# Will this change to a Trainium2 kernel pass its check?

The kernel runs 3 model parts in a row (electra, cnx2, lstm) on the 8 cores of one Trainium2 chip. It is written with Tile and Bass and kept as a source tree under src/, which a build step joins into one file. The check builds it, runs it in the instruction-level simulator with the race detector on, and compares the outputs with a reference. The source before the change passes.

## The change

~~~diff
--- a/src/cnx2/conv.py
+++ b/src/cnx2/conv.py
@@ -34,9 +34,8 @@
     norms.stats(k, rows, OWN, EPS, st, mv)
     norms.apply_halves(k, [n[:, :HALF], n[:, HALF:]], rows, OWN, mv)
     norms.turned(k, (2, 3), n, 4, OWN, COLS[b].cols(k, "g"), COLS[b].cols(k, "b"), hT)
-def run(k, b, port, loads):
+def run(k, b, port):
     banks = conv(k, b)
-    loads(k.stream.gate())
     spin(k, 4, 12)
     norm(k, b, banks)
     port.gather(k.sb(f"c{b}_hT")[:], "R p t c -> S p R t c")
--- a/src/cnx2/output.py
+++ b/src/cnx2/output.py
@@ -1,4 +1,3 @@
-from src.common.fill import fill
 from src.common.matmul import copy
 from src.common.types import BF16, P
 from src.cnx2.config import CT, D, OWN
@@ -7,10 +6,11 @@
     for t in range(CT):
         k.nc.tensor.transpose(ps[:OWN, t * P : (t + 1) * P], k.sb("c_yT")[:, t, :], k.sb("ident")[:, :])
     copy(k, k.sb("c_y")[:, 0, :], ps[:OWN, :], act=True)
-def clear(k, gate):
-    fill(k, k.sb("c_y"), k.sb("c_y")[:, 1:, :], gate)
+def clear(k):
+    k.nc.gpsimd.memset(k.sb("c_y")[:, 1:, :], 0.0)
 def send(k):
     y = k.sb("c_y")
-    k.exchange.to_rank0(lambda r: y[:] if r is None else y[:, r, :], y[:, 0, :])
+    with k.exchange.open_rank0(lambda r: y[:] if r is None else y[:, r, :]) as send:
+        send(y[:, 0, :])
     k.nc.sync.dma_start(out=k.outs[1][:, :].rearrange("(r p) n -> p r n", p=OWN), in_=y[:])
 
--- a/src/cnx2/plan.py
+++ b/src/cnx2/plan.py
@@ -5,7 +5,7 @@
 from src.common.types import BF16, CORES, F32, P
 from src.cnx2.config import BLOCKS, CT, D, FM, FS, HALO, OWN, T, TAPS, WIDE
 COLS = [
-    Columns(f"c{b}", dict(taps=TAPS * CT, g=CT, b=CT, b_down=CT, ls=CT, b_up=FM, grn=FM), "begin", "e_proj", f"c{b}_sum")
+    Columns(f"c{b}", dict(taps=TAPS * CT, g=CT, b=CT, b_down=CT, ls=CT, b_up=FM, grn=FM), "begin", "c0_conv", f"c{b}_sum")
     for b in range(BLOCKS)
 ]
 def block_spans(b):
@@ -35,7 +35,7 @@
 SPANS = [
     Span("c_mask", (P, WIDE), F32, "begin", "c0_sum"),
     Span("c_yT", (P, CT, OWN), BF16, "c1_sum", "l_recur"),
-    Span("c_y", (OWN, CORES, D), BF16, "c1_conv", "l_recur"),
+    Span("c_y", (OWN, CORES, D), BF16, "begin", "l_recur"),
     *block_spans(0),
     *block_spans(1),
 ]
--- a/src/common/exchange.py
+++ b/src/common/exchange.py
@@ -20,21 +20,24 @@
     def open(self, dst, stream=None):
         with self.k.tc.collective(replica_groups=GROUP, shared_outs=[dst], sems=1, stream=stream) as c:
             yield Port(c, dst)
-    def to_rank0(self, dst, src, stream="out"):
-        whole = dst(None)
-        with self.k.tc.collective(replica_groups=GROUP, shared_outs=[whole], sems=1, stream=stream) as c:
-            for arm in self.k.tc.SwitchCoreId([mybir.EngineType.Pool], n=ARMS):
-                rank = arm.logical % CORES
-                if rank:
-                    to = peer(arm, rank)
-                    c.remote_dma(
-                        dst(rank), src, remote_sem=c.sems[0],
-                        pid=to.peer_pid, routing_id=to.peer_routing_id, dma_engine_mask=to.peer_dma_mask,
-                    )
-                else:
-                    c.wait_entry_barrier(synchronizes=[whole])
-                    queues = sum(peer(arm, r, sender=r).peer_dma_mask.bit_count() for r in range(1, CORES))
-                    c.wait_inc(c.sems[0], queues, acquire=[whole])
+    @contextmanager
+    def open_rank0(self, dst, stream="out"):
+        whole, tc = dst(None), self.k.tc
+        with tc.collective(replica_groups=GROUP, shared_outs=[whole], sems=1, stream=stream) as c:
+            def send(src):
+                for arm in tc.SwitchCoreId([mybir.EngineType.Pool], n=ARMS):
+                    rank = arm.logical % CORES
+                    if rank:
+                        to = peer(arm, rank)
+                        c.remote_dma(
+                            dst(rank), src, remote_sem=c.sems[0],
+                            pid=to.peer_pid, routing_id=to.peer_routing_id, dma_engine_mask=to.peer_dma_mask,
+                        )
+                    else:
+                        c.wait_entry_barrier(synchronizes=[whole])
+                        queues = sum(peer(arm, r, sender=r).peer_dma_mask.bit_count() for r in range(1, CORES))
+                        c.wait_inc(c.sems[0], queues, acquire=[whole])
+            yield send
 def peer(arm, xor, sender=0):
     return get_cc_xor_peer_info(arm.logical ^ sender, xor, node_id_4=arm.node_id_4)
 
--- a/src/common/fill.py
+++ /dev/null
@@ -1,6 +0,0 @@
-def fill(k, tile, part, gate):
-    zeros = k.sb("zeros")[: part.shape[0], :256]
-    n = zeros.shape[-1]
-    out = part.rearrange("p r n -> p (r n)").rearrange("p (r n) -> p r n", n=n)
-    k.stream.load(tile, [(out, zeros.unsqueeze(1).to_broadcast(list(out.shape)))], gate=gate)
-
--- a/src/electra/config.py
+++ b/src/electra/config.py
@@ -14,5 +14,4 @@
 HALO = 3
 WIDE = OWN + 2 * HALO
 NR = HEAD + WIDE
-SLOT = 96
 
--- a/src/electra/output.py
+++ b/src/electra/output.py
@@ -1,4 +1,3 @@
-from src.common.fill import fill
 from src.common.matmul import copy
 from src.common.types import BF16, P
 from src.electra.config import D, FIRST, HALO, HEAD, KT, NR, OWN
@@ -7,12 +6,13 @@
     for c in range(KT):
         k.nc.tensor.transpose(ps[:NR, c * P : (c + 1) * P], k.sb("e_yT")[:, c, :], k.sb("ident")[:, :])
     copy(k, k.sb("e_y")[:NR, 0, :], ps[:NR, :], act=True)
-def clear(k, gate):
-    fill(k, k.sb("e_y"), k.sb("e_y")[:, 1:, :], gate)
+def clear(k):
+    k.nc.gpsimd.memset(k.sb("e_y")[:, 1:, :], 0.0)
 def send(k, behind):
     y, n = k.sb("e_y"), HEAD + HALO + OWN
     k.nc.gpsimd.tensor_copy(k.sb("scrap")[:1, :1], behind[:1, :1])
-    k.exchange.to_rank0(lambda r: y[:n] if r is None else y[:n, r, :], y[:n, 0, :])
+    with k.exchange.open_rank0(lambda r: y[:n] if r is None else y[:n, r, :]) as send:
+        send(y[:n, 0, :])
     out = k.outs[0]
     k.nc.sync.dma_start(out=out[:FIRST, :].rearrange("(r p) n -> p r n", p=HEAD), in_=y[:HEAD])
     k.nc.sync.dma_start(out=out[FIRST:, :].rearrange("(r p) n -> p r n", p=OWN), in_=y[HEAD + HALO : n])
--- a/src/electra/plan.py
+++ b/src/electra/plan.py
@@ -2,8 +2,8 @@
 from src.common.arena import Span
 from src.common.params import Columns
 from src.common.types import BF16, CORES, F32, P
-from src.electra.config import D, E, FF, FIRST, FT, HALO, HEAD, KT, NR, NT, OWN, SLOT, T
-COLS = Columns("e", dict(b_up=FT, g_a=KT, b_a=KT, g_m=KT, b_m=KT), "begin", "e_qkv", "e_out")
+from src.electra.config import D, E, FF, FIRST, FT, HALO, HEAD, KT, NR, NT, OWN, T
+COLS = Columns("e", dict(b_up=FT, g_a=KT, b_a=KT, g_m=KT, b_m=KT), "begin", "e_proj", "e_out")
 PIECES = 4
 SPANS = [
     *[Span(f"e_x{t}", (P, D), BF16, "begin", "e_qkv") for t in range(NT)],
@@ -31,7 +31,7 @@
     Span("e_st", (P, 2, 6), F32, "e_proj", "e_out"),
     Span("e_mv", (P, 4), F32, "e_proj", "e_out"),
     Span("e_yT", (P, KT, NR), BF16, "e_out", "c0_conv"),
-    Span("e_y", (SLOT, CORES, D), BF16, "e_attn", "c1_up"),
+    Span("e_y", (NR, CORES, D), BF16, "begin", "c1_up"),
     *COLS.spans,
 ]
 def specs(all8):
@@ -56,22 +56,19 @@
     load(wo, [(wo[:], i["electra_w_o"][:, :].rearrange("(p a) n -> p a n", p=P))])
     up = i["electra_w_up"][:, :].rearrange("(t p) n -> p t n", p=P)
     down = i["electra_w_down"][:, :].rearrange("(m p) n -> p m n", p=P)
-    COLS.load(k, {c: i[f"electra_{c}"][:].rearrange("(t p) -> t p", p=P) for c in COLS.sizes})
-    load(orow, [(orow[:, n * D : (n + 1) * D], i[f"electra_{c}"][:].rearrange("(o n) -> o n", o=1)) for n, c in enumerate(("b_o", "b_down"))])
     for q in range(PIECES):
         wu, wd = k.sb(f"e_wup{q}"), k.sb(f"e_wdown{q}")
         load(wu, [(wu[:], up[:, :, q * FF // PIECES : (q + 1) * FF // PIECES])])
         load(wd, [(wd[:], down[:, q * FT // PIECES : (q + 1) * FT // PIECES, :])])
-        if q == 0:
-            load_residual(k)
+        if q == 1:
+            load(orow, [(orow[:, n * D : (n + 1) * D], i[f"electra_{c}"][:].rearrange("(o n) -> o n", o=1)) for n, c in enumerate(("b_o", "b_down"))])
+            COLS.load(k, {c: i[f"electra_{c}"][:].rearrange("(t p) -> t p", p=P) for c in COLS.sizes})
 def load_residual(k):
-    res, x, pid = k.sb("e_res"), k.ins["electra_x"], k.pid
-    hi = HEAD + HALO + OWN
+    res, x, pool = k.sb("e_res"), k.ins["electra_x"], k.nc.gpsimd
+    pid, hi = pool.partition_id(), HEAD + HALO + OWN
     after = pid * OWN + (FIRST + OWN) - ((pid + 1) >> 3) * HALO
     after = k.nc.s_assert_within(after, 0, T - HALO, skip_runtime_bounds_check_because="at most T - HALO by its definition")
-    k.stream.load(res, [
-        (res[:HEAD, :], x[bass.ds(pid * HEAD, HEAD), :]),
-        (res[HEAD:hi, :], x[bass.ds(pid * OWN + (FIRST - HALO), OWN + HALO), :]),
-        (res[hi:, :], x[bass.ds(after, HALO), :]),
-    ])
+    pool.dma_start(out=res[:HEAD, :], in_=x[bass.ds(pid * HEAD, HEAD), :])
+    pool.dma_start(out=res[HEAD:hi, :], in_=x[bass.ds(pid * OWN + (FIRST - HALO), OWN + HALO), :])
+    pool.dma_start(out=res[hi:, :], in_=x[bass.ds(after, HALO), :])
 
--- a/src/lstm/mlp.py
+++ b/src/lstm/mlp.py
@@ -1,20 +1,25 @@
 from src.common.matmul import copy, group
 from src.common.types import ACT, F32, P
 from src.lstm.config import FM, H, HT, Q, ROWS
-from src.lstm.plan import COLS, of
+from src.lstm.plan import COLS, of, stream
 def up(k, c):
     n, hid = of(k, c, "nTa"), of(k, c, "hid")
     ps = k.ps(6, [P, FM, ROWS], F32, "mup")
     for m in range(FM):
         group(k, ps[:, m, :], [(k.sb(f"l_wmup{t // 3}")[:, t % 3, m * P : (m + 1) * P], n[:, :, t, :]) for t in range(HT)])
         k.nc.scalar.activation(hid[:, m, :], ps[:, m, :], ACT.Relu, bias=COLS.col(k, "b_mup", m))
-def down(k, c):
+def partial(k, c):
     hid, ys = of(k, c, "hid"), of(k, c, "ys")
     for n in range(H // 512):
         cols = slice(n * 512, (n + 1) * 512)
         ps = k.ps((7, 4, 5)[n], [P, 512], F32, "mdown")
         group(k, ps[:], [(hid[:, m, :], k.sb(f"l_wmdown{m}")[:, cols]) for m in range(FM)])
         copy(k, ys[:, cols], ps[:], act=n % 2)
-    with k.exchange.open(of(k, c, "yr")[:], stream="rows") as port:
-        port.scatter(ys[:], "R (S q) n -> S (R q) n", q=Q)
+def scatter(k, c, port):
+    port.scatter(of(k, c, "ys")[:], "R (S q) n -> S (R q) n", q=Q)
+def down(k, c, port):
+    partial(k, c)
+    scatter(k, c, port)
+def open_down(k, c):
+    return k.exchange.open(of(k, c, "yr")[:], stream=stream(c))
 
--- a/src/lstm/norm.py
+++ b/src/lstm/norm.py
@@ -1,14 +1,15 @@
 from src.common import norms
 from src.common.types import BF16
 from src.lstm.config import EPS, HS, HT, Q, ZP
-from src.lstm.plan import COLS, of
+from src.lstm.plan import COLS, of, stream
 def normalize(k, c):
     zr, n, mv = of(k, c, "zr"), of(k, c, "n"), of(k, c, "mv")
     norms.finish(k, zr[:, :, ZP:], Q, EPS, mv)
     norms.apply(k, n[:].rearrange("p (r n) -> p r n", n=HS), zr[:, :, :ZP].bitcast(BF16), Q, mv)
-def turn(k, c):
+def turn(k, c, port):
     nT = of(k, c, "nT")
     norms.turned(k, (5, 6), of(k, c, "n"), HT - 2, Q, COLS.cols(k, "g_m"), COLS.cols(k, "b_m"), nT)
-    with k.exchange.open(of(k, c, "nTa")[:], stream="rows") as port:
-        port.gather(nT[:], "R p t c -> S p R t c")
+    port.gather(nT[:], "R p t c -> S p R t c")
+def open_turn(k, c):
+    return k.exchange.open(of(k, c, "nTa")[:], stream=stream(c))
 
--- a/src/lstm/output.py
+++ b/src/lstm/output.py
@@ -1,4 +1,3 @@
-from src.common.fill import fill
 from src.common.matmul import copy, group
 from src.common.types import BF16, F32, P
 from src.lstm.config import HS, NN, NW, Q, ROWS, ZP
@@ -21,10 +20,15 @@
         copy(k, out[:Q, c, cols], ps[:Q, :], act=n % 2)
 def rows(k, c):
     close_rows(k, c, open_rows(k, c))
-def clear(k, gate):
-    fill(k, k.sb("l_y"), k.sb("l_y")[:], gate)
+def clear(k):
+    k.nc.gpsimd.memset(k.sb("l_y")[:], 0.0)
+def open_send(k, c):
+    y = k.sb("l_y")
+    return k.exchange.open_rank0(lambda r: y[:, c, :] if r is None else y[r * Q : (r + 1) * Q, c, :])
+def store(k, c):
+    k.nc.sync.dma_start(out=k.outs[2][c * ROWS : (c + 1) * ROWS, :], in_=k.sb("l_y")[:, c, :])
 def send(k, c):
-    y = k.sb("l_y")
-    k.exchange.to_rank0(lambda r: y[:, c, :] if r is None else y[r * Q : (r + 1) * Q, c, :], y[:Q, c, :])
-    k.nc.sync.dma_start(out=k.outs[2][c * ROWS : (c + 1) * ROWS, :], in_=y[:, c, :])
+    with open_send(k, c) as send:
+        send(k.sb("l_y")[:Q, c, :])
+    store(k, c)
 
--- a/src/lstm/plan.py
+++ b/src/lstm/plan.py
@@ -19,6 +19,8 @@
         Span(l + "ys", (ROWS, H), BF16, "l_recur", "l_out"),
         Span(l + "yr", (ROWS, H), BF16, "l_recur", "l_out"),
     ]
+def stream(c):
+    return f"rows{c % SETS}"
 def of(k, c, name):
     return k.sb(f"l{c % SETS}_{name}")
 SPANS = [
@@ -43,7 +45,7 @@
     *[Span(f"l_wmup{t}", (P, 3, FS), BF16, "l_recur", "l_out") for t in range(HT // 3)],
     *[Span(f"l_wmdown{m}", (P, H), BF16, "l_recur", "l_out") for m in range(FM)],
     Span("l_pick", (ROWS, Q), BF16, "begin", "l_out"),
-    Span("l_y", (ROWS, PARTS, H), BF16, "l_recur", "l_out"),
+    Span("l_y", (ROWS, PARTS, H), BF16, "begin", "l_out"),
     *COLS.spans,
     *[s for c in range(SETS) for s in part_spans(c)],
 ]
--- a/src/lstm/proj.py
+++ b/src/lstm/proj.py
@@ -1,6 +1,6 @@
 from src.common.types import BF16, F32, P
 from src.lstm.config import B, CT, HS, KR, PART, Q, ZP
-from src.lstm.plan import of
+from src.lstm.plan import of, stream
 class Sums:
     def __init__(self, k, c):
         self.k, self.c = k, c
@@ -22,7 +22,7 @@
     z = of(k, c, "z")
     k.nc.vector.bn_stats(z[:, ZP:], ps[:])
     k.nc.scalar.copy(z[:, :ZP].bitcast(BF16), ps[:])
-    with k.exchange.open(of(k, c, "zr")[:], stream="rows") as port:
+    with k.exchange.open(of(k, c, "zr")[:], stream=stream(c)) as port:
         port.scatter(z[:], "R (S q) n -> S q R n", q=Q)
 def project(k, c):
     sums = Sums(k, c)
--- a/src/lstm/tail.py
+++ b/src/lstm/tail.py
@@ -1,15 +1,21 @@
 from src.cnx2 import output as c_output
 from src.common.warm import spin
 from src.lstm import mlp, norm, output, plan, proj
+from src.lstm.config import Q
+def turn(k, c):
+    with norm.open_turn(k, c) as port:
+        norm.turn(k, c, port)
+def down(k, c):
+    with mlp.open_down(k, c) as port:
+        mlp.down(k, c, port)
 AFTER = {
     4: [(proj.project, 0)],
     5: [(norm.normalize, 0)],
-    6: [(norm.turn, 0)],
+    6: [(turn, 0)],
     7: [(mlp.up, 0)],
-    8: [(mlp.down, 0), (proj.project, 1)],
+    8: [(down, 0), (proj.project, 1)],
     9: [(norm.normalize, 1)],
-    10: [(output.rows, 0), (norm.turn, 1), (output.send, 0)],
-    11: [(mlp.up, 1)],
+    10: [(output.rows, 0), (turn, 1), (output.send, 0)],
 }
 LOADS = {i: (plan.load_up, i) for i in range(4)} | {4 + m: (plan.load_down, m) for m in range(3)}
 def load(k, step):
@@ -19,24 +25,32 @@
 def between(k, step):
     if step == 1:
         c_output.send(k)
-    if step == 2:
-        output.clear(k, k.stream.gate())
     for stage, c in AFTER.get(step, ()):
         stage(k, c)
 def rest(k):
     sums = proj.Sums(k, 2)
     sums.inputs()
+    mlp.up(k, 1)
     sums.states()
     proj.send(k, 2, sums.ps)
-    mlp.down(k, 1)
-    norm.normalize(k, 2)
-    spin(k, 4, 6)
-    norm.turn(k, 2)
+    with norm.open_turn(k, 2) as port:
+        mlp.partial(k, 1)
+        spin(k, 4, 4)
+        norm.normalize(k, 2)
+        norm.turn(k, 2, port)
+    with mlp.open_down(k, 1) as port:
+        mlp.scatter(k, 1, port)
+    with mlp.open_down(k, 2) as port:
+        spin(k, 4, 6)
+        mlp.up(k, 2)
+        mlp.down(k, 2, port)
     output.rows(k, 1)
-    output.send(k, 1)
-    mlp.up(k, 2)
-    mlp.down(k, 2)
     banks = output.open_rows(k, 2)
-    output.close_rows(k, 2, banks)
-    output.send(k, 2)
+    with output.open_send(k, 1) as send:
+        send(k.sb("l_y")[: Q, 1, :])
+    output.store(k, 1)
+    with output.open_send(k, 2) as send:
+        output.close_rows(k, 2, banks)
+        send(k.sb("l_y")[: Q, 2, :])
+    output.store(k, 2)
 
--- a/src/schedule.py
+++ b/src/schedule.py
@@ -11,62 +11,67 @@
     return [*consts.SPANS, *e_plan.SPANS, *c_plan.SPANS, *l_plan.SPANS]
 def electra(k):
     e_plan.load_first(k)
-    c_plan.load_params(k, 0)
     consts.build(k)
     begin.pick(k)
     e_plan.load_rest(k)
-    c_plan.load_params(k, 1)
+    for b in range(2):
+        c_plan.load_params(k, b)
     c_plan.load_mask(k)
     attention.prepare(k)
+    e_plan.load_residual(k)
+    e_output.clear(k)
+    c_output.clear(k)
+    l_output.clear(k)
     spin(k, 7, 7)
     k.stage("e_qkv")
     qkv.transpose_x(k)
     spin(k, 7, 3)
     qkv.project(k)
     qkv.values(k)
-    c_plan.COLS[0].build(k, 7)
-    e_plan.COLS.build(k, 7)
     k.stage("e_attn")
-    taps.bias(k, 0)
     with k.exchange.open(k.sb("e_mixT")[:]) as port:
         attention.attend(k)
         port.scatter(k.sb("e_mix")[:], "R (p a) S c -> S (R p) a c", a=4)
     k.nc.scalar.preload_act_table(ACT.Gelu_apprx_tanh)
     k.stage("e_proj")
+    e_plan.COLS.build(k, 6)
     ps = proj.open_sums(k)
-    c_plan.COLS[1].build(k, 6)
-    spin(k, 5, 13)
+    c_plan.COLS[0].build(k, 7)
+    spin(k, 5, 12)
     proj.project(k, ps)
     k.stage("e_ffn")
     y = ffn.ffn(k, {0: lambda g: c_plan.load_weights(k, 0, g), 8: lambda g: c_plan.load_weights(k, 1, g)})
     taps.build(k, 0)
+    taps.bias(k, 0)
     k.stage("e_out")
     ffn.finish(k, y)
     conv.take(k)
 LOADS = {
-    "conv": (
-        lambda k, g: [l_plan.load_input(k, g, range(4)), e_output.clear(k, g)],
-        lambda k, g: l_plan.load_state(k, g, range(2, 10)),
+    "begin": (
+        lambda k, g: l_plan.load_input(k, g, range(5)),
+        lambda k, g: l_plan.load_state(k, g, range(5, 12)),
     ),
     "up": (
-        lambda k, g: l_plan.load_input(k, g, range(4, 12)),
-        lambda k, g: [l_plan.load_state(k, g, range(10, 12)), l_plan.load_small(k, g), l_plan.load_proj(k, g)],
+        lambda k, g: l_plan.load_input(k, g, range(5, 12)),
+        lambda k, g: [l_plan.load_small(k, g), l_plan.load_proj(k, g)],
     ),
-    "down": (lambda k, g: l_plan.load_state(k, g, range(2)), lambda k, g: c_output.clear(k, g)),
+    "down": (lambda k, g: l_plan.load_state(k, g, range(5)), lambda k, g: None),
 }
 def block(k, b):
     ex, loads = k.exchange.open, {name: lambda g, f=f: f[b](k, g) for name, f in LOADS.items()}
     with ex(k.sb(f"c{b}_hTa")[:]) as port:
         k.stage(f"c{b}_conv")
+        loads["begin"](k.stream.gate())
         if b == 0:
             down.prepare(k)
-        conv.run(k, b, port, loads["conv"])
+        conv.run(k, b, port)
     if b == 0:
+        c_plan.COLS[1].build(k, 6)
         e_output.rows(k)
         conv.residual(k)
         taps.bias(k, 1)
         taps.build(k, 1, range(4))
-    spin(k, 7, 14)
+    spin(k, 7, 18)
     with ex(k.sb(f"c{b}_sums")[:]) as port:
         k.stage(f"c{b}_up")
         up.run(k, b, loads["up"])
@@ -75,7 +80,7 @@
         grn.run(k, b, port)
     if b:
         begin.select(k)
-    spin(k, 7, 5)
+    spin(k, 7, 6)
     with ex(k.sb(f"c{b}_yr")[:]) as port:
         k.stage(f"c{b}_down")
         grn.scale(k, b)
@@ -84,7 +89,7 @@
         taps.build(k, 1, range(4, 6))
     else:
         begin.double_gate(k, [f"l_win{t}" for t in range(12)])
-    spin(k, 7, 14)
+    spin(k, 7, 18)
 def cnx2(k):
     block(k, 0)
     k.stage("c0_sum")
~~~

## Review

The diff changes tile spans, fills, stream names and collective nesting. What is the full text of exchange.py as it was before the change?

~~~text
$ grep -rnE . src/common/exchange.py
1:from contextlib import contextmanager
2:from concourse import mybir
3:from concourse.replica_groups import get_cc_xor_peer_info
4:from src.common.types import CORES, GROUP
5:ARMS = 256
6:class Port:
7:    def __init__(self, c, dst):
8:        self.c, self.dst = c, dst
9:    def gather(self, src, pattern, **sizes):
10:        self._send(src, repeat=pattern, sizes=sizes or None)
11:    def scatter(self, src, pattern, **sizes):
12:        self._send(src, rearrange=pattern, sizes=sizes or None)
13:    def _send(self, src, **word):
14:        inc = self.c.remote_dma_broadcast_einops(self.dst, src, remote_sem=self.c.sems[0], **word)
15:        self.c.wait_inc(self.c.sems[0], inc, acquire=[self.dst])
16:class Exchange:
17:    def __init__(self, k):
18:        self.k = k
19:    @contextmanager
20:    def open(self, dst, stream=None):
21:        with self.k.tc.collective(replica_groups=GROUP, shared_outs=[dst], sems=1, stream=stream) as c:
22:            yield Port(c, dst)
23:    def to_rank0(self, dst, src, stream="out"):
24:        whole = dst(None)
25:        with self.k.tc.collective(replica_groups=GROUP, shared_outs=[whole], sems=1, stream=stream) as c:
26:            for arm in self.k.tc.SwitchCoreId([mybir.EngineType.Pool], n=ARMS):
27:                rank = arm.logical % CORES
28:                if rank:
29:                    to = peer(arm, rank)
30:                    c.remote_dma(
31:                        dst(rank), src, remote_sem=c.sems[0],
32:                        pid=to.peer_pid, routing_id=to.peer_routing_id, dma_engine_mask=to.peer_dma_mask,
33:                    )
34:                else:
35:                    c.wait_entry_barrier(synchronizes=[whole])
36:                    queues = sum(peer(arm, r, sender=r).peer_dma_mask.bit_count() for r in range(1, CORES))
37:                    c.wait_inc(c.sems[0], queues, acquire=[whole])
38:def peer(arm, xor, sender=0):
39:    return get_cc_xor_peer_info(arm.logical ^ sender, xor, node_id_4=arm.node_id_4)
~~~

The diff opens collectives on named streams. Where does the library define collective and the calls made in its body?

~~~text
$ grep -rnE 'def (collective|tile_critical|wait_entry_barrier|remote_dma|wait_inc|SwitchCoreId|add_dep|alloc_semaphore|remote_dma_broadcast_einops)\b' lib/concourse
(library or docs, not printed)
~~~

The grep pointed to lib/concourse/tile.py line 2266 for collective. What are its stream and order rules?

~~~text
$ cat -n lib/concourse/tile.py | sed -n '2266,2345p'
(library or docs, not printed)
~~~

The collective's stream rule goes on past line 2345 of tile.py. Which rules and code follow?

~~~text
$ cat -n lib/concourse/tile.py | sed -n '2346,2425p'
(library or docs, not printed)
~~~

tile.py lines 2361 to 2367 ask for alternate barrier semaphores where a body does not tie all cores; the new rest() leaves the two rank-0 sends on stream "out" next to each other. What does the ready signal wait for?

~~~text
$ cat -n lib/concourse/tile.py | sed -n '2425,2504p'
(library or docs, not printed)
~~~

In a rank-0 body rank 0 awaits arrivals, but ranks 1 to 7 have none. Where does tile.py speak of bodies that do not tie every core, and of a refusal of unanswered signals?

~~~text
$ grep -rnE 'alternate_barrier_sems|refuse_unanswered|_last_checked|_check_answers|unanswered' lib/concourse/tile.py
(library or docs, not printed)
~~~

The tail's present order decides what stands between the two sends on stream "out". What was tail.py before the change?

~~~text
$ cat -n src/lstm/tail.py | sed -n '1,41p'
1	from src.cnx2 import output as c_output
2	from src.common.warm import spin
3	from src.lstm import mlp, norm, output, plan, proj
4	AFTER = {
5	    4: [(proj.project, 0)],
6	    5: [(norm.normalize, 0)],
7	    6: [(norm.turn, 0)],
8	    7: [(mlp.up, 0)],
9	    8: [(mlp.down, 0), (proj.project, 1)],
10	    9: [(norm.normalize, 1)],
11	    10: [(output.rows, 0), (norm.turn, 1), (output.send, 0)],
12	    11: [(mlp.up, 1)],
13	}
14	LOADS = {i: (plan.load_up, i) for i in range(4)} | {4 + m: (plan.load_down, m) for m in range(3)}
15	def load(k, step):
16	    if step in LOADS:
17	        f, i = LOADS[step]
18	        f(k, k.stream.gate(), i)
19	def between(k, step):
20	    if step == 1:
21	        c_output.send(k)
22	    if step == 2:
23	        output.clear(k, k.stream.gate())
24	    for stage, c in AFTER.get(step, ()):
25	        stage(k, c)
26	def rest(k):
27	    sums = proj.Sums(k, 2)
28	    sums.inputs()
29	    sums.states()
30	    proj.send(k, 2, sums.ps)
31	    mlp.down(k, 1)
32	    norm.normalize(k, 2)
33	    spin(k, 4, 6)
34	    norm.turn(k, 2)
35	    output.rows(k, 1)
36	    output.send(k, 1)
37	    mlp.up(k, 2)
38	    mlp.down(k, 2)
39	    banks = output.open_rows(k, 2)
40	    output.close_rows(k, 2, banks)
41	    output.send(k, 2)
~~~

The grep of tile.py pointed to line 619 for the note on collectives of one stream. What does that note promise about order and ties between cores?

~~~text
$ cat -n lib/concourse/tile.py | sed -n '596,674p'
(library or docs, not printed)
~~~

In an "out" body rank 0 alone announces arrivals. PSUM banks are a second hazard. Which banks does open_sums hold while the moved builds use 6 and 7?

~~~text
$ cat -n src/electra/proj.py | sed -n '1,34p'
1	from src.common import norms
2	from src.common.types import F32, P
3	from src.common.warm import spin
4	from src.electra.config import D, EPS, KT, NR
5	from src.electra.plan import COLS
6	HALF = D // 2
7	class Sums:
8	    def __init__(self, k, banks, name):
9	        self.k, self.ps = k, [k.ps(b, [P, HALF], F32, name) for b in banks]
10	        self.first = True
11	    def add(self, lhsT, rhs, stop=False):
12	        for h, ps in enumerate(self.ps):
13	            self.k.nc.tensor.matmul(ps[:NR, :], lhsT, rhs[:, h * HALF : (h + 1) * HALF], start=self.first, stop=stop)
14	        self.first = False
15	    def add_block(self, lhsT, block, at):
16	        h, c = divmod(at, HALF)
17	        self.k.nc.tensor.matmul(self.ps[h][:NR, c : c + P], lhsT, block, start=False, stop=False)
18	def norm_transposed(k, sums, gain, shift, out, banks, rest):
19	    n, st, mv = k.sb("e_n"), k.sb("e_st"), k.sb("e_mv")
20	    rows = [ps[:NR, :] for ps in sums.ps]
21	    norms.stats(k, rows, NR, EPS, st, mv)
22	    norms.apply_halves(k, [n[:, :HALF], n[:, HALF:]], rows, NR, mv)
23	    spin(k, banks[0], rest[0])
24	    norms.turned(k, banks, n, KT // 2, NR, COLS.cols(k, gain), COLS.cols(k, shift), out)
25	    spin(k, banks[2], rest[1])
26	def open_sums(k):
27	    sums = Sums(k, (0, 1), "o")
28	    sums.add(k.sb("ident")[:NR, :NR], k.sb("e_res"))
29	    sums.add(k.sb("ones")[:1, :NR], k.sb("e_orow")[:, :D])
30	    return sums
31	def project(k, sums):
32	    for c in range(KT):
33	        sums.add(k.sb("e_mixT")[:, c, :], k.sb("e_wo")[:, c, :], stop=c == KT - 1)
34	    norm_transposed(k, sums, "g_a", "b_a", k.sb("e_x1T"), (2, 3, 4), (10, 4))
~~~

proj.py line 27 holds banks 0 and 1, so builds on 6 and 7 are clear. The tail moves mlp.up(1), which takes bank 6, between sums.inputs and sums.states, and adds a spin on bank 4. Which banks do the LSTM sources hold?

~~~text
$ grep -rnE 'k\.ps\(|range\(|banks|turned|def ' src/lstm
src/lstm/gates.py:4:    def __init__(self, k, step):
src/lstm/gates.py:6:        self.ps = k.ps(step % 2, [P, GATES, CU], F32, "gates")
src/lstm/gates.py:9:        self.todo += [(x[:, t % CT, rows], k.sb(f"l_win{t}")) for t in range(KT)]
src/lstm/gates.py:11:    def issue(self, x, w, stop=False):
src/lstm/gates.py:12:        for j in range(CH):
src/lstm/gates.py:17:    def inputs(self, count=None):
src/lstm/gates.py:22:    def state(self):
src/lstm/gates.py:25:        for r in range(KR):
src/lstm/recur.py:5:def run(k, load, between):
src/lstm/recur.py:9:    for step in range(STEPS):
src/lstm/recur.py:10:        slot = h[:, step + 1].rearrange("p (a j) b -> p a (j b)", j=CH)
src/lstm/proj.py:5:    def __init__(self, k, c):
src/lstm/proj.py:7:        self.ps = k.ps(4, [P, HS], F32, "z")
src/lstm/proj.py:8:    def term(self, lhsT, rhs, start=False, stop=False):
src/lstm/proj.py:9:        for t in range(PART):
src/lstm/proj.py:12:    def inputs(self):
src/lstm/proj.py:15:        for i in range(CT):
src/lstm/proj.py:17:    def states(self):
src/lstm/proj.py:19:        for r in range(KR):
src/lstm/proj.py:21:def send(k, c, ps):
src/lstm/proj.py:27:def project(k, c):
src/lstm/norm.py:5:def normalize(k, c):
src/lstm/norm.py:8:    norms.apply(k, n[:].rearrange("p (r n) -> p r n", n=HS), zr[:, :, :ZP].bitcast(BF16), Q, mv)
src/lstm/norm.py:9:def turn(k, c):
src/lstm/norm.py:11:    norms.turned(k, (5, 6), of(k, c, "n"), HT - 2, Q, COLS.cols(k, "g_m"), COLS.cols(k, "b_m"), nT)
src/lstm/output.py:6:def open_rows(k, c):
src/lstm/output.py:7:    zr, banks = of(k, c, "zr"), []
src/lstm/output.py:8:    for n in range(NN):
src/lstm/output.py:9:        ps = k.ps((4, 5, 6, 7)[n], [P, NW], F32, "last")
src/lstm/output.py:13:        group(k, ps[:Q, :].rearrange("p (r n) -> p r n", n=HS), [(k.sb("ident")[:Q, :Q], z)], start=False, stop=False)
src/lstm/output.py:14:        banks.append(ps)
src/lstm/output.py:15:    return banks
src/lstm/output.py:16:def close_rows(k, c, banks):
src/lstm/output.py:18:    for n, ps in enumerate(banks):
src/lstm/output.py:22:def rows(k, c):
src/lstm/output.py:24:def clear(k, gate):
src/lstm/output.py:26:def send(k, c):
src/lstm/tail.py:14:LOADS = {i: (plan.load_up, i) for i in range(4)} | {4 + m: (plan.load_down, m) for m in range(3)}
src/lstm/tail.py:15:def load(k, step):
src/lstm/tail.py:19:def between(k, step):
(94 lines in all)
~~~

The grep of tile.py pointed to line 763, in wait_inc, for the ready signal that follows a wait. Could a wait_inc on another stream tie the second "out" signal to other cores?

~~~text
$ cat -n lib/concourse/tile.py | sed -n '727,800p'
(library or docs, not printed)
~~~

In an "out" body ranks 1 to 7 call no wait_inc. The barrier of stream "out" stays the open hazard, since tail.py now places two rank-0 bodies next to each other. What does the check of the changed kernel report?

## Verdict

1. The change shares stream "out" between rank-0 bodies as before, but in rest() it moves up and down of part 2 ahead of send 1, and opens send 2 before close_rows(2).
2. Before, the ready signal of send 2 released l_y[:, 2, :] after close_rows wrote it. That data needed arrivals of down(2) from all cores, traced behind send 1, so the cores were likely tied.
3. Now the l_y memset of the first stage is the one traced writer of l_y[:, 2, :] before that signal, and no exchange lies between the two bodies. In a rank-0 body (exchange.py, lines 26 to 37) ranks 1 to 7 send and await no arrival. So those ranks may likely signal again once their own barrier is met.
4. A fast rank's second signal can reach a peer before a slow rank's first, and meets that peer's first barrier wait. The library asks for alternate barrier semaphores here; exchange.py passes none. This risk weighs most and likely fires as a semaphore race.
5. Banks: open_sums holds 0 and 1, builds use 6 and 7; LSTM Sums holds 4, gates 0 and 1.
6. Open: the Pool loads of e_res, which weigh less.

Forecast: semaphore race.

## The check

~~~text
tile_stack_electra_cnx2_lstm.py: 43 modules, 1290 lines
E   concourse.bass_interp.WorkerRaceCondition: Worker process crashed during simulation: 1 (exit code 1), 2 (exit code 1), 3 (exit code 1), 4 (exit code 1), 5 (exit code 1), 6 (exit code 1), 7 (exit code 1), 8 (exit code 1)
E   Worker 1 raised bass_rust.SemaphoreRace: core 2 (I-4699) increments semaphore 254:monotonic_254 from 64 to 66 and is ordered neither after Pool (I-4414)'s wait for it >= 64 nor after core 0 (I-4407) (incremented it to 50), core 1 (I-4407) (incremented it to 52), core 5 (I-4407) (incremented it to 54), core 4 (I-4407) (incremented it to 56), core 3 (I-4407) (incremented it to 58), core 2 (I-4407) (incremented it to 60), core 7 (I-4407) (incremented it to 62), core 6 (I-4407) (incremented it to 64), which that wait counted: on hardware it may land first and be what that wait saw instead.
E   (The other workers' errors are in this exception's `raised`, and on stderr.)
1 failed
~~~

## Finding the cause

The run reports that core 2's increment of monotonic_254 from 64 to 66 is unordered with a wait for 64. Which lines of check.log name I-4699, I-4414 and I-4407?

~~~text
$ grep -rnE 'I-4699|I-4414|I-4407' check.log
31:bass_rust.SemaphoreRace: core 2 (I-4699) increments semaphore 254:monotonic_254 from 66 to 68 and is ordered neither after Pool (I-4416)'s wait for it >= 64 nor after core 1 (I-4407) (incremented it to 50), core 0 (I-4407) (incremented it to 52), core 5 (I-4407) (incremented it to 54), core 4 (I-4407) (incremented i
47:bass_rust.SemaphoreRace: core 2 (I-4699) increments semaphore 254:monotonic_254 from 66 to 68 and is ordered neither after Pool (I-4413)'s wait for it >= 64 nor after core 1 (I-4407) (incremented it to 50), core 5 (I-4407) (incremented it to 52), core 0 (I-4407) (incremented it to 54), core 4 (I-4407) (incremented i
61:bass_rust.SemaphoreRace: Pool (I-4418) waits for semaphore $254 monotonic_254 >= 64, which can be met by core 1 (I-4407) (incremented it to 50), core 0 (I-4407) (incremented it to 52), core 5 (I-4407) (incremented it to 54), core 3 (I-4407) (incremented it to 56), core 4 (I-4407) (incremented it to 58), core 2 (I-44
75:bass_rust.SemaphoreRace: Pool (I-4412) waits for semaphore $254 monotonic_254 >= 64, which can be met by core 1 (I-4407) (incremented it to 50), core 0 (I-4407) (incremented it to 52), core 5 (I-4407) (incremented it to 54), core 4 (I-4407) (incremented it to 56), core 3 (I-4407) (incremented it to 58), core 2 (I-44
91:bass_rust.SemaphoreRace: core 2 (I-4699) increments semaphore 254:monotonic_254 from 66 to 68 and is ordered neither after Pool (I-4411)'s wait for it >= 64 nor after core 1 (I-4407) (incremented it to 50), core 0 (I-4407) (incremented it to 52), core 5 (I-4407) (incremented it to 54), core 7 (I-4407) (incremented i
107:bass_rust.SemaphoreRace: core 1 (I-4699) increments semaphore 254:monotonic_254 from 66 to 68 and is ordered neither after Pool (I-4417)'s wait for it >= 64 nor after core 1 (I-4407) (incremented it to 50), core 0 (I-4407) (incremented it to 52), core 5 (I-4407) (incremented it to 54), core 2 (I-4407) (incremented 
121:bass_rust.SemaphoreRace: Pool (I-4410) waits for semaphore $254 monotonic_254 >= 64, which can be met by core 6 (I-4407) (incremented it to 50), core 1 (I-4407) (incremented it to 52), core 0 (I-4407) (incremented it to 54), core 5 (I-4407) (incremented it to 56), core 4 (I-4407) (incremented it to 58), core 3 (I-4
137:bass_rust.SemaphoreRace: core 2 (I-4699) increments semaphore 254:monotonic_254 from 64 to 66 and is ordered neither after Pool (I-4414)'s wait for it >= 64 nor after core 0 (I-4407) (incremented it to 50), core 1 (I-4407) (incremented it to 52), core 5 (I-4407) (incremented it to 54), core 4 (I-4407) (incremented 
152:E   Worker 1 raised bass_rust.SemaphoreRace: core 2 (I-4699) increments semaphore 254:monotonic_254 from 64 to 66 and is ordered neither after Pool (I-4414)'s wait for it >= 64 nor after core 0 (I-4407) (incremented it to 50), core 1 (I-4407) (incremented it to 52), core 5 (I-4407) (incremented it to 54), core 4 (I
~~~

The grep of tile.py pointed to lines 1857 to 1917 for how alternate_barrier_sems and a named stream share barrier sets. What does that option allocate for a named stream?

~~~text
$ cat -n lib/concourse/tile.py | sed -n '1852,1931p'
(library or docs, not printed)
~~~

The same grep pointed to line 1998, a refusal of a stream used with and without the option. What conditions does that refusal have?

~~~text
$ cat -n lib/concourse/tile.py | sed -n '1965,2030p'
(library or docs, not printed)
~~~

The option can be given at the collective of open_rank0. What is the complete list of collective openings in the changed source, and which streams do they name?

~~~text
$ grep -rnE 'collective\(|stream=|open_rank0|exchange\.open|= k\.exchange|ex\(' src
src/electra/output.py:14:    with k.exchange.open_rank0(lambda r: y[:n] if r is None else y[:n, r, :]) as send:
src/cnx2/output.py:13:    with k.exchange.open_rank0(lambda r: y[:] if r is None else y[:, r, :]) as send:
src/schedule.py:32:    with k.exchange.open(k.sb("e_mixT")[:]) as port:
src/schedule.py:61:    ex, loads = k.exchange.open, {name: lambda g, f=f: f[b](k, g) for name, f in LOADS.items()}
src/schedule.py:62:    with ex(k.sb(f"c{b}_hTa")[:]) as port:
src/schedule.py:75:    with ex(k.sb(f"c{b}_sums")[:]) as port:
src/schedule.py:84:    with ex(k.sb(f"c{b}_yr")[:]) as port:
src/schedule.py:99:    with k.exchange.open(k.sb("l_xg")[:]) as port:
src/common/exchange.py:20:    def open(self, dst, stream=None):
src/common/exchange.py:21:        with self.k.tc.collective(replica_groups=GROUP, shared_outs=[dst], sems=1, stream=stream) as c:
src/common/exchange.py:24:    def open_rank0(self, dst, stream="out"):
src/common/exchange.py:26:        with tc.collective(replica_groups=GROUP, shared_outs=[whole], sems=1, stream=stream) as c:
src/lstm/recur.py:11:        with k.exchange.open(slot, stream="state") as port:
src/lstm/proj.py:25:    with k.exchange.open(of(k, c, "zr")[:], stream=stream(c)) as port:
src/lstm/norm.py:14:    return k.exchange.open(of(k, c, "nTa")[:], stream=stream(c))
src/lstm/output.py:27:    return k.exchange.open_rank0(lambda r: y[:, c, :] if r is None else y[r * Q : (r + 1) * Q, c, :])
src/lstm/mlp.py:24:    return k.exchange.open(of(k, c, "yr")[:], stream=stream(c))
src/build.py:112:            self.edit(n.lineno, line.index(n.name.encode(), line.index(b"class " if isinstance(n, ast.ClassDef) else b"def ", n.col_offset) + 4), n.name, self.prefix + n.name)
~~~

Five of the eight workers' lines show I-4699 incrementing against a Pool wait for 64; the other three, as far as printed, show such a wait met by signals of I-4407. tile.py lines 1890 to 1892 give two barrier sets under one key with the option, and grep shows open_rank0 is the opener on stream "out". Does taking the two sets in turn order every increment?

The message names semaphore monotonic_254, a Pool wait for at least 64 and core 2's next signal (I-4699). Eight cores adding 2 each raise it by 16 per barrier, so 64 is the end of the fourth barrier and 66 begins the fifth. Stream "out" opens five bodies: e_y, c_y and l_y parts 0, 1 and 2, so these are likely the sends of parts 1 and 2. In a rank-0 body ranks 1 to 7 receive nothing, so the fifth signal of a fast core may count for a peer's fourth wait. The change likely set this off in rest() of tail.py: open_send(k, 2) follows the send and store of part 1, ahead of close_rows. Before, down(2) lay between, and its arrivals likely ordered the signal.

~~~diff
--- a/src/common/exchange.py
+++ b/src/common/exchange.py
@@ -23,7 +23,7 @@
     @contextmanager
     def open_rank0(self, dst, stream="out"):
         whole, tc = dst(None), self.k.tc
-        with tc.collective(replica_groups=GROUP, shared_outs=[whole], sems=1, stream=stream) as c:
+        with tc.collective(replica_groups=GROUP, shared_outs=[whole], sems=1, stream=stream, alternate_barrier_sems=True) as c:
             def send(src):
                 for arm in tc.SwitchCoreId([mybir.EngineType.Pool], n=ARMS):
                     rank = arm.logical % CORES
~~~

The semaphore race likely disappears: each "out" body takes the other barrier set, and a set comes round again only after a whole barrier between. The early opening of send 2 and the tail order stay, and the check likely passes.

~~~text
tile_stack_electra_cnx2_lstm.py: 43 modules, 1290 lines
Relative error of output 0 in the simulator: 4.383e-03
Relative error of output 1 in the simulator: 5.747e-03
Relative error of output 2 in the simulator: 6.817e-03
1 passed
~~~

## Why

In rest() of src/lstm/tail.py the change opens the rank-0 send of l_y part 2 right behind the send and store of part 1, with no exchange between. Both take stream "out", where ranks 1 to 7 await no arrival. The first run raised SemaphoreRace: core 2's increment of monotonic_254 from 64 to 66, the fifth round, was ordered neither after Pool's wait for 64 nor after the increments it counted. With only alternate_barrier_sems=True added in src/common/exchange.py, the check passed. No run restored the old tail order alone, so which move exposed the race is not isolated. The five rank-0 sends on "out" passed without the option in the old source, failed without it in the changed source, and passed there with it.

Read before the verdict: lib/concourse/tile.py:2266-2345, lib/concourse/tile.py:2346-2425, lib/concourse/tile.py:2425-2504, src/lstm/tail.py:1-41, lib/concourse/tile.py:596-674, src/electra/proj.py:1-34, lib/concourse/tile.py:727-800.
